# Will this change to a Trainium2 kernel pass its check?

The kernel runs 3 model parts in a row (siglip, confl, internlm) on the 8 cores of one Trainium2 chip. It is written with Tile and Bass and kept as a source tree under src/, which a build step joins into one file. The check builds it, runs it in the instruction-level simulator with the race detector on, and compares the outputs with a reference. The source before the change passes.

## The change

~~~diff
--- a/src/common/consts.py
+++ b/src/common/consts.py
@@ -8,6 +8,7 @@
     p.drain()
     p.affine_select(ident[:, :], ident[:, :], [[-1, 128]], ALU.is_equal, 0.0, base=0, channel_multiplier=1).then_inc(s.con_pool, 1)
     v.memset(sel[:, :, :], 0.0)
+    v.memset(a["ones"][:, :], 1.0)
     v.wait_ge(s.con_pool, 1)
     v.drain()
     v.tensor_copy(a["ident32"][:, :], ident[:, :])
--- a/src/common/plan.py
+++ b/src/common/plan.py
@@ -13,9 +13,9 @@
     return out
 def constants():
     yield chain(0, 2176, ("ident", BF, 128, 128), ("sel", BF, 128, 2, 32), ("gsum", F, 128, 128), ("selg", BF, 4, 128),
-                ("perm", BF, 128, 128), ("fold", F, 128, 32), ("ident32", F, 128, 128), ("junk", F, 128, 8))
+                ("perm", BF, 128, 128), ("fold", F, 128, 32), ("ident32", F, 128, 128), ("junk", F, 128, 8), ("ones", F, 128, 1))
     yield chain(2176, 11072, ("biasA", BF, 128, 9), ("gainA", F, 128, 9), ("colC", BF, 128, 96), ("vecS", F, 128, 64),
-                ("vecC", F, 128, 96), ("taps", F, 128, 15), ("brow", BF, 4, 8, 288), ("qkvb", F, 128, 6), ("biasL", BF, 128, 4, 256))
+                ("vecC", F, 128, 96), ("taps", F, 128, 17), ("brow", BF, 4, 8, 288), ("qkvb", F, 128, 6), ("biasL", BF, 128, 4, 256))
 def owner():
     both = lambda name, dtype, n: ((name + "0", dtype, 128, n), (name + "1", dtype, 128, n))
     yield chain(11072, 22528, ("xown", F, 128, 2, 288), *both("xn", BF, 288), *both("tmp", F, 288), ("normO", BF, 128, 2, 256),
@@ -37,8 +37,8 @@
                 ("csq", F, 128, 2, 4), ("ctot", F, 128, 2, 4), ("cstall", F, 128, 8, 8), ("cn", BF, 128, 4, 128))
     yield chain(68288, 70336, ("inverse", BF, 128, 3, 128))
     yield chain(77536, 86272, ("rowL", BF, 4, 10, 256))
-    yield chain(67776, 86272, ("hI", BF, 128, 8, 128), ("it1", F, 128, 384), ("it2", F, 128, 384), ("rot", F, 128, 384), ("vN", BF, 128, 128),
-                ("snew", F, 128, 2), ("qb", BF, 128, 256), ("qI", BF, 128, 128, 2), ("sT", F, 128, 256), ("im", F, 128, 4), ("isum", F, 128, 8),
+    yield chain(67776, 86272, ("it1", F, 128, 256), ("it2", F, 128, 128), ("rot", F, 128, 128), ("prod", F, 128, 256), ("vT", BF, 128, 128),
+                ("vN", BF, 128, 128), ("qI", BF, 128, 128, 2), ("sT", F, 128, 256), ("im", F, 128, 4), ("isum", F, 128, 8),
                 ("iP", F, 128, 2, 128), ("iPb", BF, 128, 2, 128), ("idiag", BF, 128, 2, 128), ("iPT", BF, 128, 128, 2), ("mixI", BF, 128, 256))
 def weights():
     yield chain(86272, 94464, ("normS", BF, 128, 4, 288), ("normL", BF, 128, 8, 256))
@@ -50,8 +50,8 @@
                 ("cw_pw1", BF, 128, 2, 8, 128), ("cw_pw2", BF, 128, 1, 1024), ("cw_f2up", BF, 128, 8, 512), ("cw_f2down", BF, 128, 4, 1024))
     yield chain(128480, 144864, ("iw_qkv", BF, 128, 16, 512))
     yield chain(144864, 153056, ("v1", BF, 128, 32, 128))
-    yield chain(175584, SLAB, ("kTc", BF, 128, 128, 128), ("ics", BF, 128, 3, 64))
-    yield chain(191968, 208352, ("rowT", BF, 1, 1920), ("sg_qkv", BF, 128, 3, 9, 144))
+    yield chain(175584, SLAB, ("kTc", BF, 128, 128, 128))
+    yield chain(191968, 208352, ("rowT", BF, 1, 2048), ("sg_qkv", BF, 128, 3, 9, 144))
 def tables():
     for part in (constants, owner, exchange, scratch, weights):
         yield from part()
--- a/src/common/vectors.py
+++ b/src/common/vectors.py
@@ -1,14 +1,14 @@
 class Vectors:
     def __init__(self):
         self.n, self.w, self.col, self.loads, self.cuts = 0, 0, {}, [], []
-    def add(self, name, ap, k=1, blocks=1):
+    def add(self, name, ap, k=1, blocks=1, starts=(0,)):
         n = ap.shape[0]
         self.col[name] = self.w
         self.loads.append((self.n, n, ap))
         for b in range(blocks):
             m = n // blocks
             for c in range(k):
-                self.cuts.append((self.w, self.n + b * m + c, m // k, k))
+                self.cuts += [(self.w, self.n + b * m + c, m // k, k, p) for p in starts]
                 self.w += 1
         self.n += n
 class Columns:
@@ -29,8 +29,8 @@
     if not part.start:
         t.matmul(ps, a["ident"][:, :], a["sel"][:, 0, 16:17].broadcast_to([128, vec.w]), start=True, stop=True, skip_group_check=True)
     t.wait_ge(*loaded)
-    for w, lo, n, k in vec.cuts[part]:
-        x = t.matmul(ps[0:n, w : w + 1], row[:, lo : lo + (n - 1) * k + 1 : k], one, start=True, stop=True, skip_group_check=True)
+    for w, lo, n, k, p in vec.cuts[part]:
+        x = t.matmul(ps[p : p + n, w : w + 1], row[:, lo : lo + (n - 1) * k + 1 : k], one, start=True, stop=True, skip_group_check=True)
     x.then_inc(sem, 1)
 def keep(nc, ps, out, ready, sem):
     nc.vector.wait_ge(*ready)
--- a/src/confl/plan.py
+++ b/src/confl/plan.py
@@ -1,4 +1,5 @@
 from concourse import bass
+from src.confl.config import TAPS
 (F1UP, F1DOWN, WQ, WK, WV, WO, COS, SIN, B_F1, B_O, PW1U, PW1G, PW2, B_PW2, F2UP, F2DOWN, B_F2, NORMS) = range(15, 33)
 ROW = {"b_f1down": (B_F1, 4), "b_o": (B_O, 5), "b_pw2": (B_PW2, 6), "b_f2down": (B_F2, 7)}
 NORM = ("f1", "a", "c", "f2", "out")
@@ -10,7 +11,7 @@
         vec.add(n, g(n))
     for i, n in enumerate(("b_u", "b_gate")):
         vec.add(n, g("b_pw1")[bass.ds(pid * 128 + 1024 * i, 128)])
-    row.add("taps", g("taps").rearrange("j c -> (j c)"), 1, 15)
+    row.add("taps", g("taps").rearrange("j c -> (j c)"), 1, TAPS)
 def rows(w, k):
     return w.rearrange("(p c) n -> p c n", c=k)
 def load(nc, a, stream, ins, pid):
--- a/src/internlm/config.py
+++ b/src/internlm/config.py
@@ -1,4 +1,4 @@
 B = 128
-K = 16
+K = 8
 SCALE, EPS = 0.088388348, 1e-06
 
--- a/src/internlm/mix.py
+++ b/src/internlm/mix.py
@@ -3,43 +3,47 @@
 from src.internlm import plan
 from src.internlm.config import B
 def values(nc, a, s, stream):
-    t, ps = nc.tensor, a.f32(5, 256)
+    t, ps = nc.tensor, a.f32(7, 256)
     out = ps.rearrange("p (g b) -> p b g", g=2)
+    t.wait_ge(s.il_dve, 6)
+    t.wait_ge(s.il_act, 3)
     t.matmul(ps, a["vN"][:, :], a["idiag"][:, :, :].rearrange("p g b -> p (g b)"), start=True, stop=False, skip_group_check=True)
-    t.wait_ge(s.il_dve, 7)
     for b in range(B):
         part, c = divmod(b, plan.VB)
         if c == 0:
             t.wait_ge(*stream.at(plan.VALS[part]))
         x = t.matmul(out[:, b, :], a[f"v{part}"][:, c, :], a["iPT"][:, b, :], start=False, stop=b == B - 1, skip_group_check=True)
     x.then_inc(s.il_pe, 1)
-    nc.vector.wait_ge(s.il_pe, 7)
+    nc.vector.wait_ge(s.il_pe, 10)
     nc.vector.tensor_copy(a["mixI"][:, :], ps).then_inc(s.il_dve, 1)
 def project(nc, a, s, stream):
-    t, part = nc.tensor, flat(a["part0"])
+    t, part = nc.tensor, flat(a["part1"])
     t.wait_ge(*stream.at(plan.WO))
-    t.wait_ge(s.il_dve, 8)
+    t.wait_ge(s.il_dve, 7)
     for n, bank in enumerate((0, 1, 2, 3)):
+        cols = slice(n * 512, n * 512 + 512)
         for g in range(2):
-            x = t.matmul(a.f32(bank), a["mixI"][:, g * 128 : g * 128 + 128], a["iw_o"][:, g, n * 512 : n * 512 + 512], start=g == 0, stop=g == 1)
+            x = t.matmul(a.f32(bank), a["mixI"][:, g * 128 : g * 128 + 128], a["iw_o"][:, g, cols], start=g == 0, stop=g == 1)
         x.then_inc(s.il_pe, 1)
-        eng, sem = ((nc.scalar, s.il_act), (nc.vector, s.il_dve))[n % 2]
-        eng.wait_ge(s.il_pe, 8 + n)
-        (eng.tensor_copy if n % 2 else eng.copy)(part[:, n * 512 : n * 512 + 512], a.f32(bank)).then_inc(sem, 1)
-    nc.gpsimd.wait_ge(s.il_act, 5)
-    nc.gpsimd.wait_ge(s.il_dve, 10)
-    exchange.scatter(nc, s, flat(a["recv0"]).unsqueeze(1), part.unsqueeze(1), s.sct[0][0])
+        eng, sem, count = ((nc.scalar, s.il_act, 5), (nc.vector, s.il_dve, 8))[n % 2]
+        eng.wait_ge(s.il_pe, 11 + n)
+        (eng.tensor_copy if n % 2 else eng.copy)(part[:, cols], a.f32(bank)).then_inc(sem, 1)
+        nc.gpsimd.wait_ge(sem, count + n // 2)
+        exchange.scatter(nc, s, flat(a["recv1"])[:, cols].unsqueeze(1), part[:, cols].unsqueeze(1), arrival(s, n)[0])
+def arrival(s, n):
+    sem, rounds = ((s.sct[1][0], 7), (s.sct[1][1], 7), (s.conv, 2), (s.free, 2))[n]
+    return sem, ARRIVE * rounds
 def flat(t):
     return t.rearrange("p u f -> p (u f)")[:, 0:2048]
-def collect(nc, a, s, arrived):
-    t, ps, recv = nc.tensor, a.f32(6, 256), flat(a["recv0"])
+def collect(nc, a, s):
+    t, ps, recv = nc.tensor, a.f32(6, 256), flat(a["recv1"])
     t.matmul(ps, a["perm"][:, :], a["y1_1"][:, :], start=True, stop=False, skip_group_check=True)
-    t.wait_ge(s.sct[0][0], ARRIVE * arrived)
-    for z in range(2):
-        for g in range(4):
+    for g in range(4):
+        t.wait_ge(*arrival(s, g))
+        for z in range(2):
             x = t.matmul(ps[32 * g : 32 * g + 32, :], a["sel"][:, z, :], recv[:, (2 * g + z) * 256 : (2 * g + z) * 256 + 256], start=False, stop=z == 1, skip_group_check=True)
     x.then_inc(s.il_pe, 1)
-    nc.vector.wait_ge(s.il_pe, 12)
+    nc.vector.wait_ge(s.il_pe, 15)
     nc.vector.tensor_copy(a["y2"][:, :], ps).then_inc(s.il_dve, 1)
-    nc.gpsimd.wait_ge(s.il_dve, 11)
+    nc.gpsimd.wait_ge(s.il_dve, 10)
 
--- a/src/internlm/plan.py
+++ b/src/internlm/plan.py
@@ -1,12 +1,14 @@
 KEYS = 43
 W = KEYS + 7
-WO, ICOS, ISIN = range(W + 6, W + 9)
-KEY = (*range(KEYS, KEYS + 7), W + 9)
-VALS = (KEYS - 1, W + 11, W + 10, W + 12)
+WO = W + 6
+KEY = (*range(KEYS, KEYS + 7), W + 7)
+VALS = (KEYS - 1, W + 9, W + 8, W + 10)
 KB, VB = 16, 32
-def vectors(vec, ins):
+def vectors(vec, row, ins):
     for t in range(2):
         vec.add(f"ilm_g{t}", ins["internlm_g_a"][1024 * t : 1024 * t + 1024], 8)
+    for n in ("cos", "sin"):
+        row.add(n, ins[f"internlm_{n}"][0, :], starts=(0, 64))
 def keys(nc, a, stream, ins, chunks):
     src = ins["internlm_k_past"].rearrange("b k s e -> s (b k) e")
     for c in chunks:
@@ -25,6 +27,4 @@
         lo += w.shape[1]
 def last(nc, a, stream, ins):
     stream.load(nc.sync, WO, a["iw_o"][:, :, :], ins["internlm_w_o"].rearrange("(g p) n -> p g n", p=128))
-    for i, n in ((ICOS, "cos"), (ISIN, "sin")):
-        stream.load(nc.sync, i, a["ics"][:, i - ICOS, :], ins[f"internlm_{n}"].broadcast_to([128, 64]))
 
--- a/src/internlm/qkv.py
+++ b/src/internlm/qkv.py
@@ -2,62 +2,51 @@
 from src.common import tokens
 from src.common.exchange import ARRIVE
 from src.internlm import plan
-from src.internlm.config import K
+from src.internlm.config import B, K
 ALU = mybir.AluOpType
-AX = mybir.AxisListType
+OUT = ((0, 0), (0, B), (1, 0), (7, 0))
+HALF = (slice(0, 64), slice(64, 128))
 def fold(nc, a, s, stream, gains, t):
     v = nc.vector
     for i in range(3):
         v.wait_ge(*stream.at(plan.W + 2 * i + t))
-    for c in range(8):
-        w = a["iw_qkv"][:, 8 * t + c, :]
-        x = v.tensor_scalar(w, w, gains[:, c : c + 1], None, ALU.mult)
+    t and v.drain()
+    for c in range(K):
+        w, g = a["iw_qkv"][:, c, :], gains[:, c : c + 1]
+        if t:
+            x = v.scalar_tensor_tensor(w, a["iw_qkv"][:, K + c, :], g, w, ALU.mult, ALU.add)
+        else:
+            x = v.tensor_scalar(w, w, g, None, ALU.mult)
     x.then_inc(s.il_fold, 1)
-def project(nc, a, s, arrived, hook):
-    t, v, hI = nc.tensor, nc.vector, a["hI"]
-    v.wait_ge(s.gat[1], ARRIVE * arrived)
-    nc.scalar.wait_ge(s.gat[1], ARRIVE * arrived)
-    for half, eng, sem in ((0, v, s.il_dve), (1, nc.scalar, s.il_act)):
-        for c in range(4 * half, 4 * half + 4):
-            out, src = hI[:, c, :].rearrange("p (r i) -> p r i", r=8), tokens.tile(a["hall1"], c, 1)
-            x = eng.copy(out, src) if half else eng.tensor_copy(out, src)
-        x.then_inc(sem, 1)
-    t.wait_ge(s.il_dve, 2)
-    t.wait_ge(s.il_act, 1)
+def project(nc, a, s, arrived):
+    t = nc.tensor
     t.wait_ge(s.il_fold, 2)
-    for c in range(K):
-        x = t.matmul(a.f32(0), hI[:, c % 8, :], a["iw_qkv"][:, c, :], start=c == 0, stop=c == K - 1)
-        c == 11 and hook()
-    x.then_inc(s.il_pe, 1)
-def angles(nc, a, stream):
-    nc.vector.wait_ge(*stream.at(plan.ICOS))
-    nc.vector.wait_ge(*stream.at(plan.ISIN))
-    nc.vector.tensor_scalar(a["ics"][:, 2, :], a["ics"][:, 1, :], -1.0, None, ALU.mult)
+    t.wait_ge(s.kt_act, 16)
+    t.wait_ge(s.gat[1], ARRIVE * arrived)
+    for m, (bank, lo) in enumerate(OUT):
+        for c in range(K):
+            w = a["iw_qkv"][:, c, m * B : m * B + B]
+            x = t.matmul(a.bank[bank][:, lo : lo + B], w, tokens.tile(a["hall1"], c, 1), start=c == 0, stop=c == K - 1)
+        m and x.then_inc(s.il_pe, 1)
+    nc.scalar.wait_ge(s.il_pe, 4)
+    nc.scalar.copy(a["vT"][:, :], a.f32(7, B)).then_inc(s.il_act, 1)
+def angles(nc, a):
+    nc.vector.tensor_scalar(a["taps"][HALF[1], 16:17], a["taps"][HALF[1], 16:17], -1.0, None, ALU.mult)
+def turn(nc, a, ps, tmp, out):
+    v, cos, sin = nc.vector, a["taps"][:, 15:16], a["taps"][:, 16:17]
+    for z in range(2):
+        v.tensor_scalar(tmp[HALF[z], :], ps[HALF[1 - z], :], sin[HALF[1 - z], :], None, ALU.mult)
+    v.drain()
+    return v.scalar_tensor_tensor(out, ps, cos, tmp, ALU.mult, ALU.add)
 def rotate(nc, a, s):
-    t, v, ps = nc.tensor, nc.vector, a.f32(0)
+    v = nc.vector
+    q = a["qI"][:, :, :].rearrange("p b g -> p g b")
+    by_group = lambda t: t.rearrange("p (g b) -> p g b", g=2)
     v.wait_ge(s.il_pe, 2)
-    qk = ps[:, 0:384].rearrange("p (n z e) -> p n z e", n=3, z=2)
-    cos = a["ics"][:, 0, :].unsqueeze(1).broadcast_to([128, 6, 64])
-    t1, t2 = a["it1"], a["it2"]
-    v.tensor_tensor(t1[:, :].rearrange("p (n e) -> p n e", n=6), ps[:, 0:384].rearrange("p (n e) -> p n e", n=6), cos, ALU.mult)
-    for z in range(2):
-        sin = a["ics"][:, 2 - z, :].unsqueeze(1).broadcast_to([128, 3, 64])
-        v.tensor_tensor(t2[:, :].rearrange("p (n z e) -> p n z e", n=3, z=2)[:, :, z, :], qk[:, :, 1 - z, :], sin, ALU.mult)
+    turn(nc, a, by_group(a.f32(0, 2 * B)), by_group(a["it1"][:, :]), q).then_inc(s.il_dve, 1)
+    v.wait_ge(s.il_pe, 3)
+    turn(nc, a, a.f32(1, B), a["it2"][:, 0:B], a["rot"][:, :])
     v.drain()
-    v.tensor_tensor(a["qb"][:, :], t1[:, 0:256], t2[:, 0:256], ALU.add).then_inc(s.il_dve, 1)
-    t.wait_ge(s.il_dve, 3)
-    pt = a.b16(1, 256)
-    for g in range(2):
-        x = t.transpose(pt[:, g * 128 : g * 128 + 128], a["qb"][:, g * 128 : g * 128 + 128], a["ident"][:, :])
-    x.then_inc(s.il_pe, 1)
-    v.tensor_tensor(a["rot"][:, 256:384], t1[:, 256:384], t2[:, 256:384], ALU.add)
-    v.tensor_copy(a["vN"][:, :], ps[:, 384:512])
-    v.wait_ge(s.il_pe, 3)
-    v.tensor_copy(a["qI"][:, :, :], pt.rearrange("p (g b) -> p b g", g=2)).then_inc(s.il_dve, 1)
-    v.drain()
-    k = a["rot"][:, 256:384].unsqueeze(1).broadcast_to([128, 2, 128])
-    prod = t1[:, 0:256].rearrange("p (g e) -> p g e", g=2)
-    v.tensor_tensor(prod, a["qb"][:, :].rearrange("p (g e) -> p g e", g=2), k, ALU.mult)
-    v.drain()
-    v.tensor_reduce(a["snew"][:, :], prod, AX.X, ALU.add)
+    k = a["rot"][:, :].unsqueeze(1).broadcast_to([128, 2, B])
+    v.tensor_tensor(by_group(a["prod"][:, :]), q, k, ALU.mult).then_inc(s.il_dve, 1)
 
--- a/src/internlm/scores.py
+++ b/src/internlm/scores.py
@@ -3,48 +3,62 @@
 ALU = mybir.AluOpType
 ACT = mybir.ActivationFunctionType
 AX = mybir.AxisListType
-def cached(nc, a, s):
+LATE = 96
+def cached(nc, a, s, hook):
     t, ps = nc.tensor, a.f32(2, 256)
     out = ps.rearrange("p (g b) -> p b g", g=2)
-    t.wait_ge(s.il_dve, 4)
-    t.wait_ge(s.kt_act, 16)
+    t.wait_ge(s.il_dve, 2)
     for b in range(B):
+        if b == LATE:
+            t.wait_ge(s.il_dve, 3)
+            for g in range(2):
+                x = t.matmul(fresh(a)[:, g : g + 1], a["prod"][:, g * B : g * B + B], a["ones"][:, 0:1], start=True, stop=True, skip_group_check=True)
+            x.then_inc(s.il_pe, 1)
         x = t.matmul(out[:, b, :], a["kTc"][:, b, :], a["qI"][:, b, :], start=b == 0, stop=b == B - 1, skip_group_check=True)
     x.then_inc(s.il_pe, 1)
-    nc.scalar.wait_ge(s.il_pe, 4)
+    hook()
+    nc.scalar.wait_ge(s.il_pe, 6)
     nc.scalar.copy(a["sT"][:, :], ps).then_inc(s.il_act, 1)
+    t.wait_ge(s.il_act, 1)
+    t.transpose(a.b16(6, B), a["vT"][:, :], a["ident"][:, :]).then_inc(s.il_pe, 1)
+    nc.scalar.wait_ge(s.il_pe, 7)
+    nc.scalar.copy(a["vN"][:, :], a.b16(6, B)).then_inc(s.il_act, 1)
     t.wait_ge(s.il_act, 2)
     for g in range(2):
         x = t.transpose(a.f32(3, 256)[:, g * 128 : g * 128 + 128], a["sT"][:, g * 128 : g * 128 + 128], a["ident32"][:, :])
     x.then_inc(s.il_pe, 1)
-def softmax(nc, a, s):
+def fresh(a):
+    return a.bank[1][:, 256:258]
+def softmax(nc, a, s, gap):
     v, sc = a.f32(3, 256).rearrange("p (g s) -> p g s", g=2), nc.scalar
-    d, m, sn, t = nc.vector, a["im"], a["snew"], a["isum"]
-    d.wait_ge(s.il_pe, 5)
+    d, m, sn, t = nc.vector, a["im"], fresh(a), a["isum"]
+    d.wait_ge(s.il_pe, 8)
     d.tensor_reduce(m[:, 0:2], v, AX.X, ALU.max)
     d.drain()
-    d.tensor_tensor(m[:, 0:2], m[:, 0:2], sn[:, 0:2], ALU.max)
+    d.tensor_tensor(m[:, 0:2], m[:, 0:2], sn, ALU.max)
     d.drain()
     d.tensor_scalar(m[:, 2:4], m[:, 0:2], -SCALE, None, ALU.mult).then_inc(s.il_dve, 1)
-    sc.wait_ge(s.il_dve, 5)
+    sc.wait_ge(s.il_dve, 4)
     for g in range(2):
         sc.activation(a["iP"][:, g, :], v[:, g, :], ACT.Exp, bias=m[:, 2 + g : 3 + g], scale=SCALE, accum_out=t[:, g : g + 1])
         x = sc.activation(t[:, 2 + g : 3 + g], sn[:, g : g + 1], ACT.Exp, bias=m[:, 2 + g : 3 + g], scale=SCALE)
     x.then_inc(s.il_act, 1)
-    d.wait_ge(s.il_act, 3)
+    gap()
+    d.wait_ge(s.il_act, 4)
     d.tensor_tensor(t[:, 4:6], t[:, 0:2], t[:, 2:4], ALU.add)
     d.drain()
     d.reciprocal(t[:, 6:8], t[:, 4:6])
     d.drain()
     for g in range(2):
-        d.tensor_scalar(a["iPb"][:, g, :], a["iP"][:, g, :], t[:, 6 + g : 7 + g], None, ALU.mult)
-        x = d.tensor_scalar(a["idiag"][:, g, :], a["ident"][:, :], t[:, 2 + g : 3 + g], t[:, 6 + g : 7 + g], ALU.mult, ALU.mult)
+        x = d.tensor_scalar(a["iPb"][:, g, :], a["iP"][:, g, :], t[:, 6 + g : 7 + g], None, ALU.mult)
     x.then_inc(s.il_dve, 1)
-    nc.tensor.wait_ge(s.il_dve, 6)
+    for g in range(2):
+        d.tensor_scalar(a["idiag"][:, g, :], a["ident"][:, :], t[:, 2 + g : 3 + g], t[:, 6 + g : 7 + g], ALU.mult, ALU.mult)
+    nc.tensor.wait_ge(s.il_dve, 5)
     pt = a.b16(4, 256)
     for g in range(2):
         x = nc.tensor.transpose(pt[:, g * 128 : g * 128 + 128], a["iPb"][:, g, :], a["ident"][:, :])
     x.then_inc(s.il_pe, 1)
-    d.wait_ge(s.il_pe, 6)
+    d.wait_ge(s.il_pe, 9)
     d.tensor_copy(a["iPT"][:, :, :], pt.rearrange("p (g b) -> p b g", g=2)).then_inc(s.il_dve, 1)
 
--- a/src/prologue.py
+++ b/src/prologue.py
@@ -13,7 +13,7 @@
     pid = nc.sync.partition_id()
     cplan.load(nc, a, stream, ins, pid)
     cplan.vectors(vc, vt, ins, pid)
-    iplan.vectors(vc, ins)
+    iplan.vectors(vc, vt, ins)
     vectors.load(nc.sync, vt, a["rowT"], s.vec_in3)
     vectors.load_columns(nc.sync, vc, a["colC"], s.vec_in2)
     nc.tensor.wait_ge(s.con_dve, 1)
@@ -42,8 +42,8 @@
     nc.sync.wait_ge(s.conv, 16)
     iplan.values(nc, a, stream, ins, 1)
 def columns(nc, a, s, vt, vc):
-    vectors.columns(nc, a, vt, a["rowT"], a.f32(4, 15), (s.vec_in3, 16), s.vec_pe)
-    vectors.keep(nc, a.f32(4, 15), a["taps"][:, :], (s.vec_pe, 3), s.vec_dve)
+    vectors.columns(nc, a, vt, a["rowT"], a.f32(4, vt.w), (s.vec_in3, 16 * len(vt.loads)), s.vec_pe)
+    vectors.keep(nc, a.f32(4, vt.w), a["taps"][:, :], (s.vec_pe, 3), s.vec_dve)
     vectors.keep(nc, a["colC"][:, 0 : vc.w], a["vecC"][:, 0 : vc.w], (s.vec_in2, 16 * len(vc.loads)), s.vec_dve)
     for eng in (nc.scalar, nc.vector):
         eng.wait_ge(s.vec_dve, 3)
--- a/src/schedule.py
+++ b/src/schedule.py
@@ -17,10 +17,6 @@
 from src.siglip import start
 ACT = mybir.ActivationFunctionType
 BF = mybir.dt.bfloat16
-TAIL = """v3 junk hI it1 it2 rot vN snew qb qI sT im isum iP iPb idiag iPT hall1 ident ident32 ics iw_qkv kTc xown
-recv0 sel st mv tot nw tmp0 normO gsum y1_0 y1_1"""
-LAST = "vN idiag iPT v0 v1 v2 v3 mixI iw_o part0 recv0 perm y1_1 sel y2 y2all"
-LATER = "v3 y2 y2all mixI y1_0 hI it1 it2 rot vN snew qb qI sT im isum iP iPb idiag iPT".split()
 def blocks(nc, a, s, stream, vs, vc, vt, full):
     S, C = (lambda n: a["vecS"][:, vs.col[n] :]), (lambda n: a["vecC"][:, vc.col[n] :])
     C1 = lambda n: C(n)[:, 0:1]
@@ -84,10 +80,8 @@
     conv.glu(nc, a, s, stream, 1, 4, C1)
     table(nc, a, ACT.Silu, 4)
     nc.tensor.wait_ge(s.kt_act, 6)
-    iqkv.fold(nc, a, s, stream, C("ilm_g0"), 0)
     conv.taps(nc, a, s)
-    iqkv.fold(nc, a, s, stream, C("ilm_g1"), 1)
-    iqkv.angles(nc, a, stream)
+    iqkv.angles(nc, a)
     for c in (3, 4):
         keys.chunk(nc, a, s, stream, c, (2, 3))
     conv.norm(nc, a, s, C1)
@@ -102,6 +96,8 @@
         key(6 - h)
     up2 = lambda j, h, hooks: ff.up(nc, a, s, stream, h, "f2", 18 + 4 * j, 5, C("b_f2up"), cplan.F2UP, hooks)
     down2 = lambda j, h, hooks, later=None: ff.down(nc, a, s, stream, h, "f2", 18 + 4 * j, (48 + 4 * j, 34 + 4 * j, 14), cplan.F2DOWN, hooks, later)
+    for t in range(2):
+        iqkv.fold(nc, a, s, stream, C(f"ilm_g{t}"), t)
     up2(0, 1, {})
     down2(0, 1, {})
     up2(1, 0, {3: lambda: got(1, 5, 0.5)})
@@ -119,20 +115,19 @@
     for send in rest:
         send()
     key(7)
-    warm(nc, a, 5, 0)
+    warm(nc, a, 16, 0)
 def tail(nc, a, s, stream, ins, full):
     iplan.values(nc, a, stream, ins, 3)
-    got = lambda: chain.collect(nc, a, s, 0, 5, 0.5)
     outputs.send(nc, s, full[1], a["y1_1"][:, :], 1, s.yout1)
-    iqkv.project(nc, a, s, 6, got)
     table(nc, a, ACT.Exp, 5)
+    iqkv.project(nc, a, s, 6)
+    iqkv.rotate(nc, a, s)
+    scores.cached(nc, a, s, lambda: own.total(nc, a, s, 0, 5, 256))
+    scores.softmax(nc, a, s, lambda: own.update(nc, a, s, 0, 5, 256, 0.5))
     own.average(nc, a, s, 0, 5)
-    iqkv.rotate(nc, a, s)
     chain.final(nc, a, s, 0, 5)
     nc.gpsimd.wait_ge(s.y_dve, 4)
     outputs.send(nc, s, full[1], a["y1_0"][:, :], 0, s.yout1)
-    scores.cached(nc, a, s)
-    scores.softmax(nc, a, s)
 def run(tc, ins, outs):
     nc = tc.nc
     ins = {n: t[(slice(None),) * len(t.shape)] for n, t in ins.items()}
@@ -142,29 +137,23 @@
     s, stream = Sems(tc), Stream(tc)
     vs, vc, vt = vectors.Vectors(), vectors.Columns(), vectors.Vectors()
     full = [nc.dram_tensor(f"full{i}", list(o.shape), BF) for i, o in enumerate(outs[0:2])]
-    with tc.tile_critical(name="blocks", done={(s.fin, 1): a.listed(None, range(8), LATER) + [full[0][:, :]]}):
+    done = {(s.fin, 1): [full[0][:, :]], (s.fin1, 1): [full[1][:, :]], (s.fin2, 1): a.listed(None, range(8))}
+    with tc.tile_critical(name="layers", done=done):
         prologue.first(nc, a, s, stream, ins, vs, vc, vt)
         prologue.later(nc, a, s, stream, ins)
         blocks(nc, a, s, stream, vs, vc, vt, full)
-        for sem, n in ((s.gat[1], 96), (s.y_dve, 3), (s.yout0, 16 * 8), (s.il_dve, 1), (s.dn_act, 42), (s.dn_dve, 14), (s.up_act, 26)):
-            nc.sync.wait_ge(sem, n)
-        for load in (iplan.ISIN, *iplan.VALS[0:3]):
-            nc.sync.wait_ge(*stream.at(load))
-        nc.sync.nop().then_inc(s.fin, 1)
-    outputs.store(nc.sync, outs[0], full[0])
-    with tc.tile_critical(name="tail", done={(s.fin1, 1): a.listed(TAIL, (0, 1, 2, 3, 4, 5)) + [full[1][:, :]]}):
         tail(nc, a, s, stream, ins, full)
-        for sem, n in ((s.il_dve, 7), (s.yout1, 16 * 8), stream.at(iplan.VALS[3])):
-            nc.sync.wait_ge(sem, n)
-        nc.sync.nop().then_inc(s.fin1, 1)
-    outputs.store(nc.sync, outs[1], full[1])
-    with tc.tile_critical(name="last", done={(s.fin2, 1): a.listed(LAST, (0, 1, 2, 3, 5, 6))}):
         mix.values(nc, a, s, stream)
         mix.project(nc, a, s, stream)
-        mix.collect(nc, a, s, 7)
+        mix.collect(nc, a, s)
         outputs.send_blocks(nc, s, a["y2all"][:, :, :], a["y2"][:, :], s.last)
-        nc.gpsimd.wait_ge(s.sent, 16 * (1 + 24 + 12 + 16 + 1 + 1))
+        for sem, fin in ((s.yout0, s.fin), (s.yout1, s.fin1)):
+            nc.sync.wait_ge(sem, 16 * 8)
+            nc.sync.nop().then_inc(fin, 1)
+        nc.gpsimd.wait_ge(s.sent, 16 * (1 + 24 + 12 + 16 + 4 + 1))
         nc.gpsimd.wait_ge(s.last, 16)
         nc.gpsimd.nop().then_inc(s.fin2, 1)
+    for i in range(2):
+        outputs.store(nc.sync, outs[i], full[i])
     nc.sync.dma_start(out=outs[2][:, :], in_=a["y2all"][:, :, :].rearrange("p q w -> p (q w)"))
 
~~~

## Review

The diff moves the bytes of the InternLM tiles in src/common/plan.py (prod, vT and it1 inside the chain 67776 to 86272, ones after junk, kTc without ics). This read asks where those tiles now lie, which other tiles share the bytes, and how the chains are bounded.

~~~text
$ cat -n src/common/plan.py | sed -n '1,80p'
1	from concourse import mybir
2	BF, F = mybir.dt.bfloat16, mybir.dt.float32
3	SLAB = 208896
4	def chain(o, end, *items):
5	    out = {}
6	    for name, dtype, *shape in items:
7	        n = 4 if dtype == F else 2
8	        for s in shape[1:]:
9	            n *= s
10	        out[name] = (o, shape, dtype)
11	        o += -(-n // 32) * 32
12	    assert o <= end, (items[0][0], o, end)
13	    return out
14	def constants():
15	    yield chain(0, 2176, ("ident", BF, 128, 128), ("sel", BF, 128, 2, 32), ("gsum", F, 128, 128), ("selg", BF, 4, 128),
16	                ("perm", BF, 128, 128), ("fold", F, 128, 32), ("ident32", F, 128, 128), ("junk", F, 128, 8))
17	    yield chain(2176, 11072, ("biasA", BF, 128, 9), ("gainA", F, 128, 9), ("colC", BF, 128, 96), ("vecS", F, 128, 64),
18	                ("vecC", F, 128, 96), ("taps", F, 128, 15), ("brow", BF, 4, 8, 288), ("qkvb", F, 128, 6), ("biasL", BF, 128, 4, 256))
19	def owner():
20	    both = lambda name, dtype, n: ((name + "0", dtype, 128, n), (name + "1", dtype, 128, n))
21	    yield chain(11072, 22528, ("xown", F, 128, 2, 288), *both("xn", BF, 288), *both("tmp", F, 288), ("normO", BF, 128, 2, 256),
22	                *both("hsend", BF, 288), ("st", F, 128, 2, 6), ("mv", F, 128, 2, 2), ("tot", F, 128, 2, 4), ("nw", F, 128, 2, 2, 4),
23	                *both("y0_", BF, 288), *both("y1_", BF, 256), ("y2", BF, 128, 256))
24	def exchange():
25	    both = lambda name, *shape: ((name + "0", BF, *shape), (name + "1", BF, *shape))
26	    yield chain(22528, 55296, *both("hall", 128, 8, 288), *both("part", 128, 2, 1152), *both("recv", 128, 2, 1152), *both("hid", 128, 5, 256))
27	    yield chain(22528, 50176, ("h1", BF, 128, 9, 512), ("xnat", BF, 128, 4, 1152), ("xn1_0", BF, 128, 1152), ("xn1_1", BF, 128, 1152),
28	                ("st1", F, 128, 4, 3, 6), ("mv1", F, 128, 4, 2), ("nx1", F, 128, 2, 2), ("nw1", F, 128, 2, 2, 2), ("x64", BF, 64, 1152))
29	    yield chain(50176, 55296, ("y2all", BF, 128, 8, 256))
30	def scratch():
31	    yield chain(55296, 67776, ("qT", BF, 128, 2, 512), ("kT", BF, 128, 2, 512), ("V", BF, 128, 4, 144), ("P", BF, 128, 3, 512),
32	                ("PT", BF, 128, 2, 512), ("mixT", BF, 128, 2, 512), ("sm", F, 128, 4, 4))
33	    yield chain(55296, 67776, ("rowS", BF, 1, 5632))
34	    yield chain(67776, 86272, ("cs", BF, 128, 2, 4, 32), ("cexp", BF, 128, 8, 128), ("cosT", BF, 128, 512), ("sinT", BF, 128, 512),
35	                ("swap", BF, 128, 128), ("diag", BF, 128, 15, 128), ("uT", BF, 128, 526), ("qraw", BF, 128, 512), ("kraw", BF, 128, 512),
36	                ("vraw", BF, 128, 2, 256), ("rt", F, 128, 2, 256), ("sig", F, 128, 2, 256), ("cst", F, 128, 4, 6), ("cmv", F, 128, 4, 2),
37	                ("csq", F, 128, 2, 4), ("ctot", F, 128, 2, 4), ("cstall", F, 128, 8, 8), ("cn", BF, 128, 4, 128))
38	    yield chain(68288, 70336, ("inverse", BF, 128, 3, 128))
39	    yield chain(77536, 86272, ("rowL", BF, 4, 10, 256))
40	    yield chain(67776, 86272, ("hI", BF, 128, 8, 128), ("it1", F, 128, 384), ("it2", F, 128, 384), ("rot", F, 128, 384), ("vN", BF, 128, 128),
41	                ("snew", F, 128, 2), ("qb", BF, 128, 256), ("qI", BF, 128, 128, 2), ("sT", F, 128, 256), ("im", F, 128, 4), ("isum", F, 128, 8),
42	                ("iP", F, 128, 2, 128), ("iPb", BF, 128, 2, 128), ("idiag", BF, 128, 2, 128), ("iPT", BF, 128, 128, 2), ("mixI", BF, 128, 256))
43	def weights():
44	    yield chain(86272, 94464, ("normS", BF, 128, 4, 288), ("normL", BF, 128, 8, 256))
45	    yield chain(94880, 128480, ("sw_qkv", BF, 128, 3, 9, 144), ("sw_o", BF, 128, 2, 1152), ("sw_up", BF, 128, 9, 538), ("sw_down", BF, 128, 5, 1152))
46	    yield chain(94464, 102656, ("v0", BF, 128, 32, 128))
47	    yield chain(102656, 110848, ("iw_o", BF, 128, 2, 2048))
48	    yield chain(112096, 128480, ("v2", BF, 128, 32, 128), ("v3", BF, 128, 32, 128))
49	    yield chain(128480, 175584, ("cw_f1up", BF, 128, 8, 512), ("cw_f1down", BF, 128, 4, 1024), ("cw_qkv", BF, 128, 3, 8, 128), ("cw_o", BF, 128, 1, 1024),
50	                ("cw_pw1", BF, 128, 2, 8, 128), ("cw_pw2", BF, 128, 1, 1024), ("cw_f2up", BF, 128, 8, 512), ("cw_f2down", BF, 128, 4, 1024))
51	    yield chain(128480, 144864, ("iw_qkv", BF, 128, 16, 512))
52	    yield chain(144864, 153056, ("v1", BF, 128, 32, 128))
53	    yield chain(175584, SLAB, ("kTc", BF, 128, 128, 128), ("ics", BF, 128, 3, 64))
54	    yield chain(191968, 208352, ("rowT", BF, 1, 1920), ("sg_qkv", BF, 128, 3, 9, 144))
55	def tables():
56	    for part in (constants, owner, exchange, scratch, weights):
57	        yield from part()
~~~

The plan lines place it1 to mixI over 67776 to 76032 on the bytes of cs, cexp, cosT, sinT, swap, diag and inverse; ones ends at 2112 of 2176, rowT at 196064, kTc at 208352. This read, from the schedule hunks, asks what runs on each side of the removed critical boundary, and which calls use banks, counts and key chunks before tail.

~~~text
$ cat -n src/schedule.py | sed -n '58,137p'
58	    down1 = lambda h, hooks: ff.down(nc, a, s, stream, h, "f1", 10 + 4 * h, (24 + 4 * h, 18 + 4 * h, 6), cplan.F1DOWN, hooks)
59	    up1(0, {2: lambda: take(1), 3: lambda: go(1, 1, 0)})
60	    down1(0, {0: lambda: out(1, 1)})
61	    nc.tensor.wait_ge(s.tab_dve, 3)
62	    key(0)
63	    up1(1, {1: lambda: got(0, 2, 0.5), 2: lambda: go(0, 2, 1), 3: lambda: own.launch(nc, a, s, 0, 2, 256, False)})
64	    down1(1, {})
65	    cqkv.project(nc, a, s, stream, 0, 3, (26, 6), C1, {1: lambda: got(1, 2, 0.5), 2: lambda: go(1, 2, 1)})
66	    out(1, 2)
67	    cqkv.rotate(nc, a, s, 0)
68	    cqkv.project(nc, a, s, stream, 1, 3, (26, 6), C1)
69	    table(nc, a, ACT.Exp, 2)
70	    cqkv.rotate(nc, a, s, 1)
71	    for h in range(2):
72	        outputs.send(nc, s, full[0], a[f"y0_{h}"][:, :], h, s.yout0)
73	    attn.run(nc, a, s, stream, 8, 4, (32, 26, 6))
74	    table(nc, a, ACT.Sigmoid, 3)
75	    for h in range(2):
76	        got(h, 3, 1.0)
77	        go(h, 3, 2)
78	        out(h, 3)
79	    key(1)
80	    nc.tensor.wait_ge(s.dn_act, 30)
81	    nc.tensor.wait_ge(s.dn_dve, 10)
82	    conv.glu(nc, a, s, stream, 0, 4, C1)
83	    key(2)
84	    conv.glu(nc, a, s, stream, 1, 4, C1)
85	    table(nc, a, ACT.Silu, 4)
86	    nc.tensor.wait_ge(s.kt_act, 6)
87	    iqkv.fold(nc, a, s, stream, C("ilm_g0"), 0)
88	    conv.taps(nc, a, s)
89	    iqkv.fold(nc, a, s, stream, C("ilm_g1"), 1)
90	    iqkv.angles(nc, a, stream)
91	    for c in (3, 4):
92	        keys.chunk(nc, a, s, stream, c, (2, 3))
93	    conv.norm(nc, a, s, C1)
94	    nc.tensor.wait_ge(s.kt_act, 10)
95	    for j, h in enumerate((1, 0)):
96	        conv.project(nc, a, s, stream, h, (40 + 4 * j, 30 + 2 * j, 10 + 2 * j), {})
97	    nc.tensor.wait_ge(s.cv_dve, 4)
98	    for h in (1, 0):
99	        got(h, 4, 1.0)
100	        go(h, 4, 3)
101	        out(h, 4)
102	        key(6 - h)
103	    up2 = lambda j, h, hooks: ff.up(nc, a, s, stream, h, "f2", 18 + 4 * j, 5, C("b_f2up"), cplan.F2UP, hooks)
104	    down2 = lambda j, h, hooks, later=None: ff.down(nc, a, s, stream, h, "f2", 18 + 4 * j, (48 + 4 * j, 34 + 4 * j, 14), cplan.F2DOWN, hooks, later)
105	    up2(0, 1, {})
106	    down2(0, 1, {})
107	    up2(1, 0, {3: lambda: got(1, 5, 0.5)})
108	    def last_norm():
109	        own.average(nc, a, s, 1, 5)
110	        chain.final(nc, a, s, 1, 5)
111	        spread.square(nc, a, s)
112	    def last_spread():
113	        spread.average(nc, a, s, 11)
114	        spread.normalize(nc, a, s)
115	    rest = []
116	    down2(1, 0, {0: last_norm, 2: last_spread}, rest)
117	    spread.launch(nc, a, s)
118	    nc.gpsimd.wait_ge(s.gat[1], 96)
119	    for send in rest:
120	        send()
121	    key(7)
122	    warm(nc, a, 5, 0)
123	def tail(nc, a, s, stream, ins, full):
124	    iplan.values(nc, a, stream, ins, 3)
125	    got = lambda: chain.collect(nc, a, s, 0, 5, 0.5)
126	    outputs.send(nc, s, full[1], a["y1_1"][:, :], 1, s.yout1)
127	    iqkv.project(nc, a, s, 6, got)
128	    table(nc, a, ACT.Exp, 5)
129	    own.average(nc, a, s, 0, 5)
130	    iqkv.rotate(nc, a, s)
131	    chain.final(nc, a, s, 0, 5)
132	    nc.gpsimd.wait_ge(s.y_dve, 4)
133	    outputs.send(nc, s, full[1], a["y1_0"][:, :], 0, s.yout1)
134	    scores.cached(nc, a, s)
135	    scores.softmax(nc, a, s)
136	def run(tc, ins, outs):
137	    nc = tc.nc
~~~

With the section boundary gone, tail comes straight behind key(7) and warm, and the diff puts own.average and chain.final for half 0 after softmax; the banks inside own and chain were not shown. From own.total, own.update and chain.collect in those hunks, this grep lists the lines under src/confl that match f32(, b16(, bank, the il counters, s.free, s.conv or taps, to see which banks they name.

~~~text
$ grep -rnE 'f32\(|b16\(|bank|il_dve|il_pe|il_act|s\.free|s\.conv\b|"?taps"?' src/confl
src/confl/chain.py:8:    v, t, x, y, ps = nc.vector, nc.tensor, a["xown"][:, h, :], a[f"y0_{h}"], a.f32(own.BANK + h, Ws)
src/confl/tables.py:6:def expand(nc, a, s, stream, taps):
src/confl/tables.py:21:        v.tensor_scalar(a["diag"][:, j, :], ident[:, :], taps[:, j : j + 1], None, ALU.mult)
src/confl/tables.py:27:        x = t.transpose(a.b16(7)[:, n * 128 : n * 128 + 128], a["cexp"][:, n, :], a["ident"][:, :])
src/confl/tables.py:31:        x = v.tensor_copy(dst[:, :].rearrange("e (p t) -> e t p", t=4), a.b16(7)[:, 512 * i : 512 * i + 512].rearrange("e (t p) -> e t p", t=4))
src/confl/plan.py:13:    row.add("taps", g("taps").rearrange("j c -> (j c)"), 1, 15)
src/confl/conv.py:18:            x = t.matmul(a.f32(GLU[h][i], 256), w[:, i, c, :], tokens.half(hall, c), start=c == 0, stop=c == K - 1)
src/confl/conv.py:21:    nc.scalar.activation(a["sig"][:, h, :], a.f32(GLU[h][1], 256), ACT.Sigmoid, bias=vec("b_gate")).then_inc(s.glu_act, 1)
src/confl/conv.py:24:    nc.vector.scalar_tensor_tensor(a["uT"][:, 7 + 256 * h : 263 + 256 * h], a.f32(GLU[h][0], 256), vec("b_u"), a["sig"][:, h, :], ALU.add, ALU.mult).then_inc(s.glu_dve, 1)
src/confl/conv.py:25:def taps(nc, a, s):
src/confl/conv.py:30:            x = p.matmul(a.f32(CV[t], 128), a["uT"][:, t * 128 + j : t * 128 + j + 128], a["diag"][:, j, :], start=j == 0, stop=j == TAPS - 1)
src/confl/conv.py:33:        v.bn_stats(a["cst"][:, t, :], a.f32(CV[t], 128))
src/confl/conv.py:42:    exchange.gather(nc, s, a["cstall"][:, :, :], mv[:, :, :].rearrange("p t z -> p (t z)"), s.conv)
src/confl/conv.py:45:    v.wait_ge(s.conv, ARRIVE)
src/confl/conv.py:57:        v.tensor_scalar(a["cn"][:, t, :], a.f32(CV[t], 128), tot[:, 0, t : t + 1], rs[:, t : t + 1], ALU.subtract, ALU.mult).then_inc(s.cv_dve, 1)
src/confl/conv.py:59:        nc.tensor.transpose(a.b16(5 + h, 256)[:, (t % 2) * 128 : (t % 2) * 128 + 128], a["cn"][:, t, :], a["ident"][:, :]).then_inc(s.cv_tr, 1)
src/confl/conv.py:62:            nc.scalar.activation(a["mixT"][:, 0, h * 256 : h * 256 + 256], a.b16(5 + h, 256), ACT.Silu, bias=vec("b_dw"), scale=vec("g_dw")).then_inc(s.cv_act, 1)
src/confl/qkv.py:18:            x = t.matmul(a.f32(ACC[i], 256), w[:, i, c, :], tokens.half(hall, c), start=c == 0, stop=c == K - 1)
src/confl/qkv.py:24:            v.tensor_scalar(raw[:, cols], a.f32(ACC[i], 256), vec("b_k" if i else "b_q"), 1.0 if i else SCALE, ALU.add, ALU.mult).then_inc(s.rot_dve, 1)
src/confl/qkv.py:27:            nc.scalar.activation(a["vraw"][:, h, :], a.f32(ACC[2], 256), ACT.Identity, bias=vec("b_v")).then_inc(s.rot_act, 1)
src/confl/qkv.py:32:        t.matmul(a.f32(SWAP[i], 256), a["swap"][:, :], raw[:, cols], start=True, stop=True).then_inc(s.rot_pe, 1)
src/confl/qkv.py:35:        x = t.transpose(a.b16(VT, 256)[:, u * 128 : u * 128 + 128], a["vraw"][:, h, u * 128 : u * 128 + 128], a["ident"][:, :])
src/confl/qkv.py:46:        v.tensor_tensor(t1, a.f32(SWAP[i], 256), a["sinT"][:, cols], ALU.mult)
src/confl/qkv.py:55:    nc.scalar.copy(a["V"][:, 2 * h : 2 * h + 2, 0:128], a.b16(VT, 256).rearrange("p (u e) -> p u e", u=2)).then_inc(s.rot_act, 1)
~~~

This read, also from own.total and own.update in the schedule hunks, asks which engine each part of the owner code sits on, which semaphores it waits on and which PSUM bank it writes. The schedule lines showed only calls, not the bodies.

~~~text
$ cat -n src/common/own.py | sed -n '1,75p'
1	from concourse import mybir
2	from src.common import exchange
3	from src.common.exchange import ARRIVE
4	from src.common.rsqrt import rsqrt
5	ALU = mybir.AluOpType
6	BANK = 5
7	def total(nc, a, s, h, k, W):
8	    t, ps, recv, sel = nc.tensor, a.f32(BANK + h, W), a[f"recv{h}"], a["sel"]
9	    t.wait_ge(s.own_dve[h], 2 * k)
10	    for u in range(2):
11	        t.wait_ge(s.sct[h][u], ARRIVE * (k + 1))
12	        for g in range(4):
13	            i = t.matmul(ps[32 * g : 32 * g + 32, :], sel[:, u, :], recv[:, u, g * W : g * W + W], start=u == 0, stop=u == 1, skip_group_check=True)
14	    i.then_inc(s.own_pe[h], 1)
15	def prepare(nc, a, h, bias, factor=1.0):
16	    x = a["xown"][:, h, 0 : bias.shape[1]]
17	    nc.vector.scalar_tensor_tensor(x, bias, factor, x, ALU.mult, ALU.add)
18	def update(nc, a, s, h, k, W, factor=1.0):
19	    v, x = nc.vector, a["xown"][:, h, 0:W]
20	    v.drain()
21	    v.wait_ge(s.own_pe[h], 2 * k + 1)
22	    v.scalar_tensor_tensor(x, a.f32(BANK + h, W), factor, x, ALU.mult, ALU.add)
23	    v.drain()
24	    rows(nc, a, s, h, W)
25	def rows(nc, a, s, h, W):
26	    v, st, mv = nc.vector, a["st"][:, h, :], a["mv"][:, h, :]
27	    v.bn_stats(st, a["xown"][:, h, 0:W])
28	    v.drain()
29	    v.bn_aggr(mv, st)
30	    v.drain()
31	    v.scalar_tensor_tensor(mv[:, 1:2], mv[:, 0:1], mv[:, 0:1], mv[:, 1:2], ALU.mult, ALU.add).then_inc(s.own_dve[h], 1)
32	def average(nc, a, s, h, k):
33	    nc.tensor.wait_ge(s.own_dve[h], 2 * k + 1)
34	    nc.tensor.matmul(a.f32(BANK + h, 2), a["gsum"][:, :], a["mv"][:, h, :], start=True, stop=True).then_inc(s.own_pe[h], 1)
35	def moments(nc, a, s, h, k, eps):
36	    v, ps, tot = nc.vector, a.f32(BANK + h, 2), a["tot"][:, h, :]
37	    v.wait_ge(s.own_pe[h], 2 * k + 2)
38	    v.tensor_scalar(tot[:, 1:2], ps[:, 1:2], eps, None, ALU.add)
39	    v.drain()
40	    v.scalar_tensor_tensor(tot[:, 2:3], ps[:, 0:1], ps[:, 0:1], tot[:, 1:2], ALU.mult, ALU.subtract)
41	    return ps[:, 0:1], rsqrt(v, tot[:, 2:3], a["nw"][:, h, :, 0:1])
42	def normalize(nc, a, s, h, k, W, eps, gain, bias):
43	    v, xn, tmp, K = nc.vector, a[f"xn{h}"][:, 0:W], a[f"tmp{h}"][:, 0:W], W // 32
44	    mean, r = moments(nc, a, s, h, k, eps)
45	    v.scalar_tensor_tensor(tmp, a["xown"][:, h, 0:W], mean, gain, ALU.subtract, ALU.mult)
46	    v.drain()
47	    v.scalar_tensor_tensor(xn, tmp, r, bias, ALU.mult, ALU.add)
48	    v.drain()
49	    v.transpose(a[f"hsend{h}"][:, 0:W].rearrange("p (c t) -> p c t", c=K), xn.rearrange("p (q c) -> p c q", c=K)).then_inc(s.own_dve[h], 1)
50	def launch(nc, a, s, h, k, W, hold=True):
51	    nc.gpsimd.wait_ge(s.own_dve[h], 2 * k + 2)
52	    exchange.gather(nc, s, a[f"hall{h}"][:, :, 0:W], a[f"hsend{h}"][:, 0:W], s.gat[h])
53	    if hold:
54	        nc.gpsimd.wait_ge(s.gat[h], ARRIVE * (k + 1))
~~~

The own.py lines put total and average on the tensor engine and update on the vector engine, in PSUM banks 5 and 6 for halves 0 and 1; the src/confl list gave conv.py line 42 as a gather onto s.conv. Since mix.arrival now reuses s.conv, s.free and s.sct[1], this grep over src asks which lines add to them, wait on them or define ARRIVE and the sent count.

~~~text
$ grep -rnE 's\.conv\b|s\.free\b|sct\[|ARRIVE =|"(conv|free|sct|sent|gat)|s\.sent|def (chunk|warm|table|values|last|scatter|gather|send_blocks|listed)|stream\.at = |free =|conv =' src
src/prologue.py:42:    nc.sync.wait_ge(s.conv, 16)
src/schedule.py:108:    def last_norm():
src/schedule.py:112:    def last_spread():
src/schedule.py:166:        nc.gpsimd.wait_ge(s.sent, 16 * (1 + 24 + 12 + 16 + 1 + 1))
src/internlm/mix.py:5:def values(nc, a, s, stream):
src/internlm/mix.py:31:    exchange.scatter(nc, s, flat(a["recv0"]).unsqueeze(1), part.unsqueeze(1), s.sct[0][0])
src/internlm/mix.py:37:    t.wait_ge(s.sct[0][0], ARRIVE * arrived)
src/internlm/plan.py:14:def values(nc, a, stream, ins, c):
src/internlm/plan.py:26:def last(nc, a, stream, ins):
src/internlm/keys.py:3:def chunk(nc, a, s, stream, c, banks):
src/common/warm.py:1:def warm(nc, a, n, bank):
src/common/warm.py:5:def table(nc, a, func, i):
src/common/outputs.py:6:        nc.gpsimd.remote_dma_broadcast_einops(out, part, remote_sem=sem, local_sem=s.sent, repeat="R u i w -> S R u i w")
src/common/outputs.py:7:def send_blocks(nc, s, every, src, sem):
src/common/outputs.py:9:    nc.gpsimd.remote_dma_broadcast_einops(every, part, remote_sem=sem, local_sem=s.sent, repeat="R q i w -> S (R i) q w")
src/common/arena.py:19:    def listed(self, names, banks, without=()):
src/common/mlp.py:45:def scatter(nc, a, s, h, u, D, copies):
src/common/mlp.py:48:    exchange.scatter(nc, s, a[f"recv{h}"][:, u : u + 1, 0:D], a[f"part{h}"][:, u : u + 1, 0:D], s.sct[h][u])
src/common/plan.py:55:def tables():
src/common/own.py:11:        t.wait_ge(s.sct[h][u], ARRIVE * (k + 1))
src/common/exchange.py:1:ARRIVE = 16
src/common/exchange.py:2:def gather(nc, s, out, src, sem):
src/common/exchange.py:3:    return nc.gpsimd.remote_dma_broadcast_einops(out, src, remote_sem=sem, local_sem=s.sent, repeat="R p f -> S p R f")
src/common/exchange.py:4:def scatter(nc, s, out, src, sem):
src/common/exchange.py:5:    return nc.gpsimd.remote_dma_broadcast_einops(out, src, remote_sem=sem, local_sem=s.sent, rearrange="R (S i) u f -> S (R i) u f")
src/common/exchange.py:7:    i = nc.gpsimd.remote_sem_update_broadcast(sem, s.sent, release=list(bufs))
src/common/sems.py:9:REMOTE = ["gat0", "gat1", "sct00", "sct01", "sct10", "sct11", "conv", "yout0", "yout1", "last", "free"]
src/confl/conv.py:42:    exchange.gather(nc, s, a["cstall"][:, :, :], mv[:, :, :].rearrange("p t z -> p (t z)"), s.conv)
src/confl/conv.py:45:    v.wait_ge(s.conv, ARRIVE)
src/siglip/attn.py:14:    exchange.credit(nc, s, s.free, *(a[n][:] for n in ("recv0", "recv1", "hall0", "hall1")))
src/siglip/attn.py:15:    nc.gpsimd.wait_ge(s.free, exchange.ARRIVE)
src/siglip/qkv.py:61:def values(nc, a, s):
~~~

The list gave s.conv two waits, the vector engine at conv.py line 45 and the sync engine at prologue.py line 42, and s.free one at attn.py line 15, with ARRIVE 16. Whether a second round on s.conv can meet that sync wait is open. This read of src/prologue.py asks which loads follow line 42 on sync, and how vec_in3 and vec_pe are counted.

~~~text
$ cat -n src/prologue.py | sed -n '1,60p'
1	from src.common import consts, vectors
2	from src.confl import plan as cplan
3	from src.internlm import plan as iplan
4	from src.siglip import entry, qkv
5	from src.siglip import plan as splan
6	def first(nc, a, s, stream, ins, vs, vc, vt):
7	    splan.vectors(vs, ins)
8	    vectors.load(nc.scalar, vs, a["rowS"], s.vec_in)
9	    splan.load(nc, a, stream, ins)
10	    consts.make(nc, a, s)
11	    nc.sync.wait_ge(*stream.at(splan.WV))
12	    splan.load_rest(nc, a, s, stream, ins)
13	    pid = nc.sync.partition_id()
14	    cplan.load(nc, a, stream, ins, pid)
15	    cplan.vectors(vc, vt, ins, pid)
16	    iplan.vectors(vc, ins)
17	    vectors.load(nc.sync, vt, a["rowT"], s.vec_in3)
18	    vectors.load_columns(nc.sync, vc, a["colC"], s.vec_in2)
19	    nc.tensor.wait_ge(s.con_dve, 1)
20	    ps, loaded = a.f32(7, vs.w), (s.vec_in, 16 * len(vs.loads))
21	    vectors.columns(nc, a, vs, a["rowS"], ps, loaded, s.vec_pe, slice(0, 18))
22	    nc.scalar.wait_ge(s.vec_pe, 1)
23	    nc.scalar.copy(a["biasA"][:, :], ps[:, 0:9])
24	    nc.scalar.copy(a["gainA"][:, :], ps[:, 9:18]).then_inc(s.col_act, 1)
25	    qkv.clear(nc, a, s)
26	    entry.residual_load(nc, a, s, ins, nc.gpsimd.partition_id())
27	    nc.tensor.wait_ge(s.col_act, 1)
28	    vectors.columns(nc, a, vs, a["rowS"], ps, loaded, s.vec_pe, slice(18, None))
29	def later(nc, a, s, stream, ins):
30	    nc.sync.wait_ge(s.v_pe, 4)
31	    iplan.values(nc, a, stream, ins, 0)
32	    iplan.keys(nc, a, stream, ins, range(2))
33	    nc.sync.wait_ge(s.vec_pe, 3)
34	    nc.sync.wait_ge(s.up_pe, 1)
35	    iplan.keys(nc, a, stream, ins, range(2, 7))
36	    nc.sync.wait_ge(s.gat[1], 48)
37	    iplan.weights(nc, a, stream, ins)
38	    iplan.last(nc, a, stream, ins)
39	    iplan.keys(nc, a, stream, ins, range(7, 8))
40	    iplan.values(nc, a, stream, ins, 2)
41	    nc.sync.wait_ge(s.dn_pe, 40)
42	    nc.sync.wait_ge(s.conv, 16)
43	    iplan.values(nc, a, stream, ins, 1)
44	def columns(nc, a, s, vt, vc):
45	    vectors.columns(nc, a, vt, a["rowT"], a.f32(4, 15), (s.vec_in3, 16), s.vec_pe)
46	    vectors.keep(nc, a.f32(4, 15), a["taps"][:, :], (s.vec_pe, 3), s.vec_dve)
47	    vectors.keep(nc, a["colC"][:, 0 : vc.w], a["vecC"][:, 0 : vc.w], (s.vec_in2, 16 * len(vc.loads)), s.vec_dve)
48	    for eng in (nc.scalar, nc.vector):
49	        eng.wait_ge(s.vec_dve, 3)
~~~

The same list put the value loads in src/internlm/plan.py, and prologue.py takes the key loads from there too; the diff renumbers some of them. Which engine issues each load, on which index, and what the v3 load issued from tail waits for now that the critical boundary is gone is asked of these lines.

~~~text
$ cat -n src/internlm/plan.py | sed -n '1,30p'
1	KEYS = 43
2	W = KEYS + 7
3	WO, ICOS, ISIN = range(W + 6, W + 9)
4	KEY = (*range(KEYS, KEYS + 7), W + 9)
5	VALS = (KEYS - 1, W + 11, W + 10, W + 12)
6	KB, VB = 16, 32
7	def vectors(vec, ins):
8	    for t in range(2):
9	        vec.add(f"ilm_g{t}", ins["internlm_g_a"][1024 * t : 1024 * t + 1024], 8)
10	def keys(nc, a, stream, ins, chunks):
11	    src = ins["internlm_k_past"].rearrange("b k s e -> s (b k) e")
12	    for c in chunks:
13	        stream.load(nc.sync, KEY[c], a["kTc"][:, KB * c : KB * c + KB, :], src[:, KB * c : KB * c + KB, :])
14	def values(nc, a, stream, ins, c):
15	    src = ins["internlm_v_past"].rearrange("b k s e -> s (b k) e")
16	    stream.load(nc.sync, VALS[c], a[f"v{c}"][:, :, :], src[:, VB * c : VB * c + VB, :])
17	def weights(nc, a, stream, ins):
18	    lo, i = 0, W
19	    for n in ("w_q", "w_k", "w_v"):
20	        w = ins[f"internlm_{n}"]
21	        for t in range(2):
22	            out = a["iw_qkv"][:, 8 * t : 8 * t + 8, lo : lo + w.shape[1]]
23	            stream.load(nc.sync, i, out, w[1024 * t : 1024 * t + 1024, :].rearrange("(p c) n -> p c n", c=8))
24	            i += 1
25	        lo += w.shape[1]
26	def last(nc, a, stream, ins):
27	    stream.load(nc.sync, WO, a["iw_o"][:, :, :], ins["internlm_w_o"].rearrange("(g p) n -> p g n", p=128))
28	    for i, n in ((ICOS, "cos"), (ISIN, "sin")):
29	        stream.load(nc.sync, i, a["ics"][:, i - ICOS, :], ins[f"internlm_{n}"].broadcast_to([128, 64]))
~~~

From own.total and own.update, which replace chain.collect in tail at schedule.py line 125, this read of src/confl/chain.py asks what chain.collect did besides those two calls and what chain.final does on the vector engine for half 0.

~~~text
$ cat -n src/confl/chain.py | sed -n '1,45p'
1	from src.common import own
2	from src.confl.config import EPS, W
3	MOVES = ((0, 0, 256, 0, 0), (1, 0, 32, 0, 256), (1, 32, 224, 1, 0), (2, 0, 64, 1, 224), (2, 64, 192, 2, 0), (3, 0, 96, 2, 192), (3, 96, 160, 3, 0))
4	def collect(nc, a, s, h, k, factor):
5	    own.total(nc, a, s, h, k, W)
6	    own.update(nc, a, s, h, k, W, factor)
7	def handover(nc, a, s, h, k, Ws):
8	    v, t, x, y, ps = nc.vector, nc.tensor, a["xown"][:, h, :], a[f"y0_{h}"], a.f32(own.BANK + h, Ws)
9	    own.total(nc, a, s, h, k, Ws)
10	    v.drain()
11	    v.wait_ge(s.own_pe[h], 2 * k + 1)
12	    v.tensor_tensor(y[:, :], ps, x[:, 0:Ws], own.ALU.add).then_inc(s.y_dve, 1)
13	    t.wait_ge(s.y_dve, h + 1)
14	    for g, lo, n, src, first in MOVES:
15	        i = t.matmul(ps[32 * g : 32 * g + 32, lo : lo + n], a["ident"][:, 32 * src : 32 * src + 32], y[:, first : first + n], start=True, stop=True, skip_group_check=True)
16	    i.then_inc(s.hand_pe, 1)
17	    v.wait_ge(s.hand_pe, h + 1)
18	    v.tensor_copy(x[:, 0:W], ps[:, 0:W])
19	    v.drain()
20	    own.rows(nc, a, s, h, W)
21	def norm(a, n):
22	    return (a["normL"][:, 2 * n, :], a["normL"][:, 2 * n + 1, :]) if n < 4 else (a["normO"][:, 0, :], a["normO"][:, 1, :])
23	def settle(nc, a, s, h, k, n):
24	    own.average(nc, a, s, h, k)
25	    own.normalize(nc, a, s, h, k, W, EPS, *norm(a, n))
26	    own.prepare(nc, a, h, a["biasL"][:, n, :], (0.5, 1.0, 1.0, 0.5)[n])
27	def final(nc, a, s, h, k):
28	    v, x, tmp, (gain, bias) = nc.vector, a["xown"][:, h, 0:W], a[f"tmp{h}"][:, 0:W], norm(a, 4)
29	    mean, r = own.moments(nc, a, s, h, k, EPS)
30	    v.scalar_tensor_tensor(tmp, x, mean, gain, own.ALU.subtract, own.ALU.mult)
31	    v.drain()
32	    v.scalar_tensor_tensor(a[f"y1_{h}"][:, :], tmp, r, bias, own.ALU.mult, own.ALU.add).then_inc(s.y_dve, 1)
~~~

Lines 41 to 43 of prologue.py answer: behind the sync wait on s.conv come the v1 load and, from tail, v3, while rowT covers the key bytes of chunk 4 guarded by vec_pe 3; chain.collect is total plus update. No printed line orders that sync wait before a second round from peers. How does the race detector treat semaphore waits and increments?

~~~text
$ grep -rnE '[Ss]emaphore.*(race|unordered|not ordered|happens|ambig)|(race|unordered|happens).*[Ss]emaphore|semaphore_race|SemaphoreRace' docs
(library or docs, not printed)
~~~

The schedule puts down2(1, 0), key(7) and warm ahead of project, which now writes banks 0, 1 and 7 behind kt_act 16. Which lines over src/common name banks and the down evacuation counts, or define tokens.tile, which gives its shape to the matmul that now reads hall1?

~~~text
$ grep -rnE 's\.(il_dve|il_pe|il_act|kt_act|dn_dve|dn_act)\b.*|BANKS? =|(UP|DN|DOWN|ACC|GLU|CV) = |def (tile|half|chunk|down|square|average)|a\.f32\(bank|key = ' src/common
src/common/tokens.py:1:def half(hall, c):
src/common/tokens.py:3:def tile(hall, c, u):
src/common/warm.py:4:        nc.tensor.matmul(a.f32(bank), a["ident"][:, :], zeros, start=True, stop=True, skip_group_check=True)
src/common/arena.py:5:BANKS = 8
src/common/mlp.py:21:def down(nc, a, s, h, n, D, lhs, sizes, w, ready, loaded, both, hooks, later=None):
src/common/mlp.py:24:    t.wait_ge(s.dn_act, n[1])
src/common/mlp.py:25:    t.wait_ge(s.dn_dve, n[2])
src/common/mlp.py:29:            t.wait_ge(*((s.dn_dve, n[2] + q // 2) if dve else (s.dn_act, n[1] + (q // 2 if both else q - 1))))
src/common/mlp.py:38:        (eng.tensor_copy(out, ps) if dve else eng.copy(out, ps)).then_inc(s.dn_dve if dve else s.dn_act, 1)
src/common/mlp.py:46:    nc.gpsimd.wait_ge(s.dn_act, copies[0])
src/common/mlp.py:47:    nc.gpsimd.wait_ge(s.dn_dve, copies[1])
src/common/vectors.py:44:        ps, k = a.f32(banks[j // per]), min(per, n - j)
src/common/own.py:6:BANK = 5
src/common/own.py:32:def average(nc, a, s, h, k):
~~~

The docs list pointed to 02-psum.md line 206: unordered accesses by two engines to one bank and quadrant conflict whatever the bytes; s.conv stays open. tokens.tile's shape was not shown. Line 38 of mlp.py evacuates on two engines: which banks does the last down use, and what orders them before project?

~~~text
$ cat -n src/common/mlp.py | sed -n '1,50p'
1	from concourse import mybir
2	from src.common import exchange, tokens
3	from src.common.exchange import ARRIVE
4	ACT = mybir.ActivationFunctionType
5	def up(nc, a, s, h, n, K, w, sizes, func, bias, arrived, loaded, hooks):
6	    t, hall, hid = nc.tensor, a[f"hall{h}"], a[f"hid{h}"]
7	    t.wait_ge(s.gat[h], ARRIVE * arrived)
8	    t.wait_ge(*loaded)
9	    for m, rows in enumerate(sizes):
10	        ps = a.f32((n + m) % 2, 256)
11	        if n + m > 1:
12	            t.wait_ge(s.up_act, n + m - 1)
13	        for c in range(K):
14	            i = t.matmul(ps[0:rows, :], w(c, m), tokens.half(hall, c), start=c == 0, stop=c == K - 1)
15	        i.then_inc(s.up_pe, 1)
16	        nc.scalar.wait_ge(s.up_pe, n + m + 1)
17	        nc.scalar.activation(hid[0:rows, m, :], ps[0:rows, :], func, bias=bias(m)[0:rows, 0:1]).then_inc(s.up_act, 1)
18	        hooks.get(m, lambda: None)()
19	def pieces(D):
20	    return [(u, lo, min(512, D - lo)) for u in range(2) for lo in range(0, D, 512)]
21	def down(nc, a, s, h, n, D, lhs, sizes, w, ready, loaded, both, hooks, later=None):
22	    t, part, count = nc.tensor, a[f"part{h}"], len(pieces(D)) // 2
23	    t.wait_ge(*loaded)
24	    t.wait_ge(s.dn_act, n[1])
25	    t.wait_ge(s.dn_dve, n[2])
26	    for q, (u, lo, cols) in enumerate(pieces(D)):
27	        ps, dve = a.f32(2 + q % 2, cols), both and q % 2
28	        if q > 1:
29	            t.wait_ge(*((s.dn_dve, n[2] + q // 2) if dve else (s.dn_act, n[1] + (q // 2 if both else q - 1))))
30	        for m, rows in enumerate(sizes):
31	            if q == 0 or (u == 1 and lo == 0):
32	                t.wait_ge(*ready[m] if q == 0 else ready[-1])
33	            i = t.matmul(ps, lhs(m, u), w[0:rows, m, lo : lo + cols], start=m == 0, stop=m == len(sizes) - 1)
34	        i.then_inc(s.dn_pe, 1)
35	        eng = nc.vector if dve else nc.scalar
36	        eng.wait_ge(s.dn_pe, n[0] + q + 1)
37	        out = part[:, u, lo : lo + cols]
38	        (eng.tensor_copy(out, ps) if dve else eng.copy(out, ps)).then_inc(s.dn_dve if dve else s.dn_act, 1)
39	        hooks.get(q, lambda: None)()
40	        if q % count == count - 1:
41	            u and hooks.get("last", lambda: None)()
42	            copies = n[1] + (q // 2 if both else q) + 1, n[2] + ((q + 1) // 2 if both else 0)
43	            send = lambda u=u, copies=copies: scatter(nc, a, s, h, u, D, copies)
44	            send() if later is None else later.append(send)
45	def scatter(nc, a, s, h, u, D, copies):
46	    nc.gpsimd.wait_ge(s.dn_act, copies[0])
47	    nc.gpsimd.wait_ge(s.dn_dve, copies[1])
48	    exchange.scatter(nc, s, a[f"recv{h}"][:, u : u + 1, 0:D], a[f"part{h}"][:, u : u + 1, 0:D], s.sct[h][u])
~~~

Lines 27 and 35 of mlp.py show banks 2 and 3, with the scalar engine alone when both is false; the caller's both flag was not shown, but dn_dve stays 14 over both halves. That leaves s.conv: which rule in the library judges a wait for 16 against later increments from peers that are not ordered with it?

~~~text
$ grep -rnE '[Ss]emaphore ?[Rr]ace|SemaphoreRace|SemRace|(wait|increment).*(race|unordered|not ordered|concurrent|ambiguous)|race_detect.*sem' lib/concourse
(library or docs, not printed)
~~~

The library list named a SemaphoreRace class but showed no rule, so that question stays unanswered by its lines. A printed parallel weighs on it: prologue.py line 36 waits on sync for s.gat[1] at 48, while schedule.py line 118 shows that count reaching 96. The remaining question is whether the changed kernel passes the check.

## Verdict

1. The change merges three critical sections, computes transposed q, k and v from hall1, interleaves half 0's final norm with softmax, and scatters the InternLM output in four pieces through part1 and recv1.
2. Memory: ones ends at 2112 of 2176, rowT at 196064 and kTc at 208352. Chunk 4's load, over rowT, still waits for vec_pe 3 (prologue.py 33). v3's load stands behind line 36's wait for gat[1] 48.
3. The section boundary ordered tail's banks. Now dn_act, kt_act 16 and gat[1] 96 likely do: up uses banks 0 and 1, down 2 and 3 (mlp.py 10, 27). The banks of key(7) and spread were not read.
4. Half 0's total, average and moments use bank 5 (own.py 8, 34, 36); chain.final now follows softmax, but values moves to bank 7. Bank 6's transpose follows half 1's moments; collect follows vN through il_act 3.
5. il_pe 2 to 15, il_dve 2 to 10 and il_act 1 to 6 match their increments, given one earlier il_pe and il_dve. No cycle appears: total, update, average, final keep order.
6. recv1 is free once gat[1] reaches 96. Arrivals are 7 rounds on sct[1], 2 on conv and free.
7. The largest risk is sync's wait for conv 16 against round two. Every first-round arrival precedes round two, through conv.py 45 and gat[1], so it likely passes. The detector's rule and tokens.tile's shape stay open.

Forecast: passes.

## The check

~~~text
tile_stack_siglip_confl_internlm.py: 41 modules, 1416 lines
Relative error of output 0 in the simulator: 3.649e-03
Relative error of output 1 in the simulator: 4.975e-03
Relative error of output 2 in the simulator: 6.490e-03
1 passed
~~~

## What the pass rests on

The check passed with relative errors of 3.649e-03, 4.975e-03 and 6.490e-03, so the changed kernel does pass. Of the choices in the diff, the move of mix.values to bank 7 guards the norm of half 0, which now follows softmax. Does the race detector object when bank 5 is put back?

Bank 7 in mix.values keeps its products off bank 5, where own.average (own.py 34) leaves half 0's averaged moments. own.moments and chain.final read them on the vector engine (own.py 38 and 40, chain.py 30), now after the iPT copy of softmax. values waits for il_dve 6, which that copy gives, and for il_act 3; neither covers the later reads. With bank 5 the tensor engine's first product is unordered with them, and the mean and the mean square may be overwritten.

~~~diff
--- a/src/internlm/mix.py
+++ b/src/internlm/mix.py
@@ -3,7 +3,7 @@
 from src.internlm import plan
 from src.internlm.config import B
 def values(nc, a, s, stream):
-    t, ps = nc.tensor, a.f32(7, 256)
+    t, ps = nc.tensor, a.f32(5, 256)
     out = ps.rearrange("p (g b) -> p b g", g=2)
     t.wait_ge(s.il_dve, 6)
     t.wait_ge(s.il_act, 3)
~~~

Data race: the build should succeed and the race detector should stop the run with a RaceCondition or PsumBankConflict on bank 5, between a tensor-engine matmul of mix.values and a vector-engine read in own.moments or chain.final.

~~~text
tile_stack_siglip_confl_internlm.py: 41 modules, 1416 lines
E   concourse.bass_interp.WorkerRaceCondition: Worker process crashed during simulation: 1 (exit code 1), 2 (exit code 1), 4 (exit code 1), 5 (exit code 1), 6 (exit code 1), 8 (exit code 1)
E   Worker 1 raised bass_rust.PsumBankConflict: PSUM bank conflict (core 0): PE WRITE(bank5) and the earlier DVE READ(bank5) both use PSUM bank 5, partitions 0-31, and nothing orders them: the earlier instruction is DVE instruction #429 and engine PE is only synchronized with DVE instructions through #428. Two engines may not access one 2048-byte PSUM bank within the same 32-partition quadrant at the same time, reads included and whether or not their bytes overlap (here partitions 0-127 on DVE and 0-127 on PE): the bank is one single-ported RAM per partition and the hardware does not arbitrate. On trn2 the NEFF runs to completion and NRT reports TRAINIUM_NC_ERROR_TYPE_PSUM_COLLISION (NRT_EXEC_COMPLETED_WITH_ERR, code 1004), a colliding read can return corrupted data and a colliding Activation or DVE write is mostly dropped; measured for every pairing of a PE write, an Activation read or write and a DVE read or write in one block, clean across quadrants and across banks. Order the two with a semaphore wait, or put them on different banks. (neuron-cc's scheduler fences such pairs, in a
E   Prior Instruction I-3471 : DVE TensorScalarPtr wait:S[own_pe0]>=12 out=[dt.float32@timed_kernel/tot_122_set+1:[[8, 128], [1, 1]]] in=[dt.float32@bank5_set+1:[[512, 128], [1, 1]], 0.00001] op0=AluOpType.add reverse0=False op1=AluOpType.bypass reverse1=False apply_transpose=False is_tensor_scalar_addr=False is_scalar_tensor_tensor=False is_tensor_tensor_scan=False negate_second_output=False  layer=timed_kernel
E   Current Instruction I-3494 :  PE Matmult wait:S[il_act]>=3 out=[dt.float32@bank5_set:[[512, 128], [1, 256]]] in=[dt.bfloat16@timed_kernel/idiag_187_set:[[256, 128], [1, 256]], dt.bfloat16@timed_kernel/vN_180_set:[[128, 128], [1, 128]]] start_tensor_calc=True stop_tensor_calc=False tile_size=(128, 128) tile_position=(0, 0)  layer=timed_kernel
E   Prior READ AP: PhysicalAccessPattern(ap=[[512, 128], [1, 1]], offset=1, dtype=dt.float32, dynamic_ap_info=None, memref='bank5', memsetref='bank5_set', shape_register=None, bass_ap=None)
E   Current WRITE AP: PhysicalAccessPattern(ap=[[512, 128], [1, 256]], offset=0, dtype=dt.float32, dynamic_ap_info=None, memref='bank5', memsetref='bank5_set', shape_register=None, bass_ap=None)
E   Prior Instruction Traceback:
E     File "test_sim_stack_siglip_confl_internlm.py", line 1161, in test_tile_stack_siglip_confl_internlm
E       _rtest()
E     File "test_sim_stack_siglip_confl_internlm.py", line 867, in test_tile_stack_siglip_confl_internlm
E       _ret = tile_stack_siglip_confl_internlm_kernel(tc, ins, outs)
E     File "src/main.py:6, in tile_stack_siglip_confl_internlm_kernel
E       schedule__run(tc, ins, outs)
E     File "src/schedule.py:145, in schedule__run
E       schedule__tail(nc, a, s, stream, ins, full)
E     File "src/schedule.py:128, in schedule__tail
E       confl_chain__final(nc, a, s, 0, 5)
E     File "src/confl/chain.py:29, in confl_chain__final
E       mean, r = common_own__moments(nc, a, s, h, k, confl_config__EPS)
E     File "src/common/own.py:38, in common_own__moments
E       v.tensor_scalar(tot[:, 1:2], ps[:, 1:2], eps, None, common_own__ALU.add)
E   Current Instruction Traceback:
E     File "test_sim_stack_siglip_confl_internlm.py", line 1161, in test_tile_stack_siglip_confl_internlm
E       _rtest()
E     File "test_sim_stack_siglip_confl_internlm.py", line 867, in test_tile_stack_siglip_confl_internlm
E       _ret = tile_stack_siglip_confl_internlm_kernel(tc, ins, outs)
E     File "src/main.py:6, in tile_stack_siglip_confl_internlm_kernel
E       schedule__run(tc, ins, outs)
E     File "src/schedule.py:146, in schedule__run
E       internlm_mix__values(nc, a, s, stream)
E     File "src/internlm/mix.py:10, in internlm_mix__values
E       t.matmul(ps, a["vN"][:, :], a["idiag"][:, :, :].rearrange("p g b -> p (g b)"), start=True, stop=False, skip_group_check=True)
E   (The other workers' errors are in this exception's `raised`, and on stderr.)
1 failed
~~~

## Why

In the changed kernel, own.moments (src/common/own.py line 38) reads half 0's moments in PSUM bank 5 on the vector engine after softmax's iPT copy. mix.values (src/internlm/mix.py) waits on the tensor engine for il_dve 6, given by that copy, and for il_act 3; neither covers the later read. Its products in bank 7 stay off that bank. With bank 5 restored, worker 1 raised PsumBankConflict between the matmul at mix.py line 10 and that read. The runs do not isolate the other orders, such as the second round on s.conv.

In these runs, values on bank 5 failed where the vector read stood behind the last vector increment the tensor engine had awaited; it held before the change, where the read stood ahead of such an increment and a section boundary lay between, and bank 7 held in the version that passed.

Read before the verdict: src/common/plan.py:1-80, src/schedule.py:58-137, src/common/own.py:1-75, src/prologue.py:1-60, src/internlm/plan.py:1-30, src/confl/chain.py:1-45, src/common/mlp.py:1-50.
